# Will this change to a Trainium2 kernel pass its check?

The kernel runs 3 model parts in a row (eva02, sana, gemma270) on the 8 cores of one Trainium2 chip. It is written with Tile and Bass and kept as a source tree under src/, which a build step joins into one file. The check builds it, runs it in the instruction-level simulator with the race detector on, and compares the outputs with a reference. The source before the change passes.

## The change

~~~diff
--- a/src/common/consts.py
+++ b/src/common/consts.py
@@ -15,7 +15,7 @@
     c["eye32"] = c["raw"][:, 0:128]
     c["pair"] = shelf.put("pair", [128, 256], BF16)
     c["eye"], c["swap"] = c["pair"][:, 0:128], c["pair"][:, 128:256]
-    for name, n, dtype in (("ones", 128, BF16), ("ones32", 128, FP32), ("zero", 8, FP32), ("minus_half", 16, FP32), ("spare", 8, FP32)):
+    for name, n, dtype in (("ones", 128, BF16), ("ones32", 128, FP32), ("zero", 8, FP32), ("minus_half", 16, FP32), ("spare", 8, FP32), ("eps_share", 1, FP32)):
         c[name] = shelf.put(name, [128, n], dtype)
     c["hot"] = shelf.put("hot", [128, 4, 128], BF16)
     c["spare_row"] = c["hot"].rearrange("p a b -> p (a b)")
@@ -27,7 +27,7 @@
     m.const["eye32_at"] = batch.all
 def build(m):
     nc, c = m.nc, m.const
-    for name, value in (("ones", 1.0), ("ones32", 1.0), ("zero", 0.0), ("minus_half", -0.5)):
+    for name, value in (("ones", 1.0), ("ones32", 1.0), ("zero", 0.0), ("minus_half", -0.5), ("eps_share", 256e-6 / 640)):
         c["ones_at"] = m.pool.mark(nc.gpsimd.memset(c[name], value))
     m.pool.wait(c["ones_at"])
     m.pool.mark(nc.gpsimd.tensor_tensor(c["spare"][:, 0:1], c["ones32"][:, 0:1], c["minus_half"][:, 0:1], OP.pow))
--- a/src/eva02/attend.py
+++ b/src/eva02/attend.py
@@ -59,11 +59,14 @@
 def run(m, L, cols, after_rows):
     for tile in range(8):
         peaks.find(m, L, 0, tile, 2 * (tile % 3))
+        if tile == 4:
+            peaks.round_peaks(m, L, 0, 0)
+        if tile == 7:
+            peaks.move_peaks(m, L, 0, 0, 6)
         warm.keep(m, 7, 1)
-        if tile == 4:
-            peaks.to_row(m, L, 0, 0, 6)
     peaks.score(m, L, 1, 0, 4)
-    peaks.to_row(m, L, 0, 1, 7)
+    peaks.round_peaks(m, L, 0, 1)
+    peaks.move_peaks(m, L, 0, 1, 7)
     peaks.reduce(m, L, 1, 0, 4, False)
     after_rows()
     scores(m, L, 0)
@@ -75,8 +78,9 @@
             scores(m, L, step + 2)
             peaks.find(m, L, 1, step + 2, 6, False)
         elif step == 6:
-            peaks.to_row(m, L, 1, 0, 6)
-            peaks.to_row(m, L, 1, 1, 7)
+            for half in range(2):
+                peaks.round_peaks(m, L, 1, half)
+                peaks.move_peaks(m, L, 1, half, 6 + half)
             scores(m, L, 8)
         elif step == 7:
             scores(m, L, 9)
--- a/src/eva02/layer.py
+++ b/src/eva02/layer.py
@@ -15,7 +15,7 @@
         m.dve.mark(m.nc.vector.memset(L.zhT[0 : C.OLD, g, C.HID_KT - 1, :], 0.0))
 def begin(m, L):
     L.rstd_at, L.z_at, L.turned, L.hT_at = {}, {}, {}, {0: [], 1: []}
-    L.scored, L.raw_at, L.products_at, L.turn_free, L.turns, L.arm_at, L.row_at, L.peak_at, L.mix_at = {}, {}, {}, [None, None], 0, {}, {}, {}, {}
+    L.scored, L.rounded, L.raw_at, L.products_at, L.turn_free, L.turns, L.arm_at, L.row_at, L.peak_at, L.mix_at = {}, {}, {}, {}, [None, None], 0, {}, {}, {}, {}
     L.p_at, L.p_free = [None] * 3, [None] * 3
 def projections(m, L, cols, strided):
     act, dve = m.act, m.dve
--- a/src/eva02/peaks.py
+++ b/src/eva02/peaks.py
@@ -19,16 +19,18 @@
 def find(m, L, h, tile, pair, whole=True):
     score(m, L, h, tile, pair)
     reduce(m, L, h, tile, pair, whole)
-def to_row(m, L, h, half, bank):
-    tiles = range(half * 4, half * 4 + 4)
+def round_peaks(m, L, h, half):
     four = slice(half * 4, half * 4 + 4)
-    m.dve.wait(L.peak_at[h, tiles[-1]])
+    m.dve.wait(L.peak_at[h, half * 4 + 3])
     first, second = L.peak[:, h, four, 0], L.peak[:, h, four, h]
-    m.pe.wait(m.dve.mark(m.nc.vector.tensor_tensor(L.peak16[:, h, four], first, second, OP.max)))
+    L.rounded[h, half] = m.dve.mark(m.nc.vector.tensor_tensor(L.peak16[:, h, four], first, second, OP.max))
+def move_peaks(m, L, h, half, bank):
+    m.pe.wait(L.rounded[h, half])
     m.bank_wait(bank)
     row = slice(ROW[h], ROW[h] + 1)
-    for i, t in enumerate(tiles):
+    for i in range(4):
         out = m.psum.bank(bank)[row, i * 128 : (i + 1) * 128]
+        t = half * 4 + i
         inst = m.nc.tensor.matmul(out, L.peak16[:, h, t : t + 1], m.const["eye"], start=True, stop=True)
     m.act.wait(m.pe.mark(inst), L.arm_filled)
     mark = m.act.mark(m.nc.scalar.copy(L.arm["q"][row, h, half * 512 : half * 512 + 512], m.psum.bank(bank)[row, :]))
--- a/src/gemma270/attend.py
+++ b/src/gemma270/attend.py
@@ -4,50 +4,37 @@
 ACT = mybir.ActivationFunctionType
 T = C.TILES
 def scores(m, L):
-    t, v = m.nc.tensor, m.nc.vector
+    t = m.nc.tensor
     m.pe.wait(L.q_at, *L.keys_at)
     m.bank_wait(6)
     for b in range(C.SEQS):
-        for tile in range(T):
-            at = (b * T + tile) * 4
+        for tile in range(T + 1):
+            at = (b * (T + 1) + tile) * 4
             for f in range(2):
-                inst = t.matmul(m.psum.bank(6)[:, at : at + 4], L.k[:, b, tile, f, :], L.q16[:, b, f, :], start=f == 0, stop=f == 1)
+                keys = L.k[:, b, tile, f, :] if tile < T else L.k16[:, f, b : b + 1].to_broadcast([128, 128])
+                inst = t.matmul(m.psum.bank(6)[:, at : at + 4], keys, L.q16[:, b, f, :], start=f == 0, stop=f == 1)
     L.s_at = m.pe.mark(inst)
-    m.dve.wait(L.q_at)
-    for b in range(C.SEQS):
-        k = L.k16[:, :, b : b + 1].to_broadcast([128, 2, 4])
-        done = m.dve.mark(v.tensor_tensor(L.prod[:, b, :, :], L.q16[:, b, :, :], k, OP.mult))
-    m.pe.wait(done, m.const["ones_at"])
-    m.bank_wait(5)
-    for f in range(2):
-        inst = t.matmul(m.psum.bank(5, 8).rearrange("p (b h) -> p b h", h=4), m.const["ones32"], L.prod[:, :, f, :], start=f == 0, stop=f == 1)
-    m.dve.wait(m.pe.mark(inst))
-    L.new_at = m.dve.mark(v.tensor_copy(L.s[:, :, T, :], m.psum.bank(5, 8).rearrange("p (b h) -> p b h", h=4)))
-    m.bank_free(L.new_at, 5)
 def softmax(m, L):
     t, v, dve = m.nc.tensor, m.nc.vector, m.dve
-    past = m.psum.bank(6, 2 * T * 4).rearrange("p (b t h) -> p b t h", t=T, h=4)
+    all_scores = m.psum.bank(6, 2 * (T + 1) * 4).rearrange("p (b t h) -> p b t h", t=T + 1, h=4)
     dve.wait(L.s_at)
     peak = L.peak.rearrange("p (b h) -> p b h", h=4)
-    done = dve.mark(v.tensor_reduce(peak, past.rearrange("p b t h -> p b h t"), mybir.AxisListType.X, OP.max))
+    done = dve.mark(v.tensor_reduce(peak, all_scores.rearrange("p b t h -> p b h t"), mybir.AxisListType.X, OP.max))
     m.pe.wait(done)
     m.bank_wait(3)
-    turned = m.psum.bank(3)[0:8, 0:128]
-    dve.wait(m.pe.mark(t.transpose(turned, L.peak, m.const["eye32"])))
+    turned = m.psum.half_words(3)[0:8, 0:128]
+    dve.wait(m.pe.mark(t.transpose(turned, L.peak, m.const["eye"])))
     done = dve.mark(v.tensor_reduce(L.top[0:8, 0:1], turned, mybir.AxisListType.X, OP.max))
     m.bank_free(done, 3)
     dve.wait(done)
-    diag = L.diag[0:8, 5, 0:8]
-    m.pe.wait(dve.mark(v.tensor_scalar(diag, m.const["eye32"][0:8, 0:8], L.top[0:8, 0:1], None, OP.mult)))
+    m.pe.wait(dve.mark(v.tensor_scalar(L.diag16[0:8, :], m.const["eye"][0:8, 0:8], L.top[0:8, 0:1], None, OP.mult)))
     m.bank_wait(7)
-    dve.wait(m.pe.mark(t.matmul(m.psum.bank(7, 8), m.const["ones32"][0:8, :], diag, start=True, stop=True)), L.new_at)
-    top = L.sums.rearrange("p (b h) -> p b h", h=4)
-    done = dve.mark(v.tensor_tensor(top, m.psum.bank(7, 8).rearrange("p (b h) -> p b h", h=4), L.s[:, :, T, :], OP.max))
+    dve.wait(m.pe.mark(t.matmul(m.psum.bank(7, 8), m.const["ones"][0:8, :], L.diag16[0:8, :], start=True, stop=True)))
+    done = dve.mark(v.tensor_copy(L.sums, m.psum.bank(7, 8)))
     m.bank_free(done, 7)
     dve.wait(done)
-    for b in range(2):
-        dve.mark(v.tensor_tensor(L.s[:, b, 0:T, :], past[:, b, :, :], top[:, b, :].unsqueeze(1).to_broadcast([128, T, 4]), OP.subtract))
-    done = dve.mark(v.tensor_tensor(L.s[:, :, T, :], L.s[:, :, T, :], top, OP.subtract))
+    top = L.sums.rearrange("p (b h) -> p b h", h=4).unsqueeze(2).to_broadcast([128, 2, T + 1, 4])
+    done = dve.mark(v.tensor_tensor(L.s, all_scores, top, OP.subtract))
     m.bank_free(done, 6)
     m.act.wait(done)
     flat = "p b t h -> p (b t h)"
@@ -75,6 +62,7 @@
     dve.wait(dve.mark(v.tensor_tensor(total, total, L.p[:, :, T, :], OP.add)))
     over = dve.mark(v.reciprocal(L.top, L.top))
     x = L.qkv[:, 10:12, :]
+    dve.wait(L.v_at)
     for b in range(2):
         vnew = x[:, :, b : b + 1].to_broadcast([128, 2, 4])
         fresh = dve.mark(v.tensor_tensor(L.fresh[:, b, :, :], vnew, L.p[:, b, T, :].unsqueeze(1).to_broadcast([128, 2, 4]), OP.mult))
--- a/src/gemma270/ffn.py
+++ b/src/gemma270/ffn.py
@@ -47,7 +47,9 @@
     m.bank_free(done, 7)
     got = m.exchange.spread("parts", L.parts, flat, [done], repeat="R p c -> S p R c")
     dve.wait(got)
-    L.sum_at = dve.mark(v.tensor_reduce(L.fin.rearrange("p k n -> p (k n)"), L.parts.rearrange("p r c -> p c r"), mybir.AxisListType.X, OP.add))
+    for n in (4, 2):
+        dve.wait(dve.mark(v.tensor_tensor(L.parts[:, 0:n, :], L.parts[:, 0:n, :], L.parts[:, n : 2 * n, :], OP.add)))
+    L.sum_at = dve.mark(v.tensor_tensor(L.fin.rearrange("p k n -> p (k n)"), L.parts[:, 0, :], L.parts[:, 1, :], OP.add))
 def finish(m, L):
     t, v, dve = m.nc.tensor, m.nc.vector, m.dve
     flat = "p k n -> p (k n)"
--- a/src/gemma270/layer.py
+++ b/src/gemma270/layer.py
@@ -2,6 +2,7 @@
 def attention(m, L, y1_at):
     qkv.tokens(m, L, y1_at)
     qkv.project(m, L)
+    qkv.input_norm(m, L)
     qkv.heads(m, L)
     attend.scores(m, L)
     attend.softmax(m, L)
--- a/src/gemma270/plan.py
+++ b/src/gemma270/plan.py
@@ -18,15 +18,16 @@
         self.diag = w.put("diag", [128, 6, 16], FP32)
         self.tmp = w.put("tmp", [128, 80], FP32)
         self.h = w.put("h", [128, C.KT, 2], BF16)
+        self.xsq = w.put("xsq", [128, C.KT, 10], FP32)
         self.qkv = w.put("qkv", [128, 12, 2], FP32)
         self.a = w.put("a", [128, 5, 2, 2], FP32)
         self.b = w.put("b", [128, 5, 2, 2], FP32)
         self.q16 = w.put("q16", [128, 2, 2, 4], BF16)
         self.k16 = w.put("k16", [128, 2, 2], BF16)
-        self.prod = w.put("prod", [128, 2, 2, 4], FP32)
         self.s = w.put("s", [128, 2, C.TILES + 1, 4], FP32)
         self.p = w.put("p", [128, 2, C.TILES + 1, 4], BF16)
-        self.peak = w.put("peak", [128, 8], FP32)
+        self.peak = w.put("peak", [128, 8], BF16)
+        self.diag16 = w.put("diag16", [128, 8], BF16)
         self.top = w.put("top", [128, 8], FP32)
         self.sums = w.put("sums", [128, 8], FP32)
         self.fresh = w.put("fresh", [128, 2, 2, 4], FP32)
--- a/src/gemma270/project.py
+++ b/src/gemma270/project.py
@@ -1,6 +1,7 @@
 from concourse import mybir
 from src.gemma270 import config as C, rms, tables
 OP = mybir.AluOpType
+ACT = mybir.ActivationFunctionType
 def project(m, L):
     t, v, dve = m.nc.tensor, m.nc.vector, m.dve
     w0, w1 = m.stream.use("g_o0"), m.stream.use("g_o1d", 0)
@@ -10,13 +11,14 @@
         for k in range(8):
             w = w0[:, k, :] if k < 5 else w1[:, k - 5, :]
             inst = t.matmul(m.psum.bank(2)[:, 2 * j : 2 * j + 2], w[:, j * 128 : (j + 1) * 128], L.mix[:, k, :], start=k == 0, stop=k == 7)
-    dve.wait(m.pe.mark(inst))
-    y_at = dve.mark(v.tensor_copy(L.y, m.psum.bank(2, 10).rearrange("p (k b) -> p k b", b=2)))
-    m.bank_free(y_at, 2)
-    sq = L.sq[:, 0:10].rearrange("p (k b) -> p k b", b=2)
-    done = rms.square(m, sq, L.y, y_at)
+    summed = m.pe.mark(inst)
+    ps, sq = m.psum.bank(2, 10), L.sq[:, 0:10].rearrange("p (k b) -> p k b", b=2)
+    m.act.wait(summed)
+    done = m.act.mark(m.nc.scalar.activation(L.sq[:, 0:10], ps, ACT.Square, bias=m.const["zero"][:, 0:1]))
     r, ready = rms.rstd(m, L, 2, [sq[:, k, :] for k in range(C.KT)], C.D, 3, done)
-    gained = dve.mark(v.tensor_tensor(L.y, L.y, tables.one_plus(L, 1, 2), OP.mult))
+    dve.wait(summed, done)
+    gained = dve.mark(v.tensor_tensor(L.y, ps.rearrange("p (k b) -> p k b", b=2), tables.one_plus(L, 1, 2), OP.mult))
+    m.bank_free([done, gained], 2)
     dve.wait(gained, ready)
     scaled = dve.mark(v.tensor_tensor(L.y, L.y, r.unsqueeze(1).to_broadcast([128, 5, 2]), OP.mult))
     m.bank_free(scaled, 4)
--- a/src/gemma270/qkv.py
+++ b/src/gemma270/qkv.py
@@ -10,16 +10,9 @@
     for k in range(C.KT):
         inst = t.transpose(ps[:, k, :], L.y1[:, k * 128 : (k + 1) * 128], m.const["eye"])
     m.dve.wait(m.pe.mark(inst))
+    L.h_at = m.dve.mark(v.tensor_tensor(L.h, ps[:, :, order.LAST], tables.one_plus(L, 0, 2), OP.mult))
     L.xT_at = m.dve.mark(v.tensor_copy(L.xT, ps[:, :, order.LAST]))
     m.bank_free(L.xT_at, 0)
-    sq = L.sq[:, 0:10].rearrange("p (k b) -> p k b", b=2)
-    done = rms.square(m, sq, L.xT, L.xT_at)
-    r, ready = rms.rstd(m, L, 0, [sq[:, k, :] for k in range(C.KT)], C.D, 1, done)
-    tmp = L.tmp[:, 0:10].rearrange("p (k b) -> p k b", b=2)
-    gained = m.dve.mark(v.tensor_tensor(tmp, L.xT, tables.one_plus(L, 0, 2), OP.mult))
-    m.dve.wait(ready, gained)
-    L.h_at = m.dve.mark(v.tensor_tensor(L.h, tmp, r.unsqueeze(1).to_broadcast([128, 5, 2]), OP.mult))
-    m.bank_free(L.h_at, 2)
 def project(m, L):
     t = m.nc.tensor
     views = [m.stream.use("g_q0"), m.stream.use("g_q1k", 0), m.stream.use("g_q1k", 1), m.stream.use("g_vg", 0)]
@@ -29,16 +22,26 @@
     for j, (w, i) in enumerate(tiles):
         for k in range(C.KT):
             inst = t.matmul(m.psum.bank(3)[:, 2 * j : 2 * j + 2], w[:, k, i * 128 : (i + 1) * 128], L.h[:, k, :], start=k == 0, stop=k == C.KT - 1)
-    m.dve.wait(m.pe.mark(inst))
-    L.qkv_at = m.dve.mark(m.nc.vector.tensor_copy(L.qkv, m.psum.bank(3, 24).rearrange("p (j b) -> p j b", b=2)))
-    m.bank_free(L.qkv_at, 3)
+    L.projected = m.pe.mark(inst)
+def input_norm(m, L):
+    v, dve = m.nc.vector, m.dve
+    dve.wait(L.xT_at)
+    wide = L.xsq.rearrange("p k (h b) -> p k h b", b=2)
+    x = L.xT.unsqueeze(2).to_broadcast([128, C.KT, 5, 2])
+    L.xsq_at = dve.mark(v.tensor_tensor(wide, x, x, OP.mult))
+    L.r, L.r_at = rms.rstd(m, L, 0, [L.xsq[:, k, 0:2] for k in range(C.KT)], C.D, 1, L.xsq_at)
 def heads(m, L):
     v, dve = m.nc.vector, m.dve
+    dve.wait(L.projected)
+    L.qkv_at = dve.mark(v.tensor_copy(L.qkv, m.psum.bank(3, 24).rearrange("p (j b) -> p j b", b=2)))
     x = L.qkv[:, 0:10, :].rearrange("p (h f) b -> p h f b", f=2)
     sq = L.sq[:, 0:20].rearrange("p (f h b) -> p h f b", f=2, b=2)
+    m.bank_free(L.qkv_at, 3)
     done = rms.square(m, sq, x, L.qkv_at)
-    r, ready = rms.rstd(m, L, 1, [L.sq[:, 10 * f : 10 * f + 10] for f in range(2)], C.HEAD, 4, done)
+    pieces = [(L.sq[:, 10 * f : 10 * f + 10], m.const["ones32"]) for f in range(2)] + [(L.xsq[:, k, :], m.const["eps_share"]) for k in range(C.KT)]
+    r, ready = rms.rstd(m, L, 1, pieces, C.HEAD, 4, done, C.EPS * C.EPS)
     cos = L.rot[:, 0, :, :].unsqueeze(3).to_broadcast([128, 5, 2, 2])
+    dve.wait(L.qkv_at)
     one = dve.mark(v.tensor_tensor(L.a, x, cos, OP.mult))
     for f in range(2):
         sin = L.rot[:, 1, :, f : f + 1].to_broadcast([128, 5, 2])
@@ -52,4 +55,7 @@
         k = dve.mark(v.tensor_tensor(L.k16[:, f, :], L.a[:, 4, f, :], r5[:, 4, :], OP.mult))
     L.q_at = k
     m.bank_free(k, 5)
+    dve.wait(L.r_at)
+    L.v_at = dve.mark(v.tensor_tensor(L.qkv[:, 10:12, :], L.qkv[:, 10:12, :], L.r.unsqueeze(1).to_broadcast([128, 2, 2]), OP.mult))
+    m.bank_free(L.v_at, 2)
 
--- a/src/gemma270/rms.py
+++ b/src/gemma270/rms.py
@@ -4,15 +4,17 @@
 def square(m, out, x, after):
     m.dve.wait(after)
     return m.dve.mark(m.nc.vector.tensor_tensor(out, x, x, OP.mult))
-def rstd(m, L, slot, pieces, width, bank, after):
-    t, v, n = m.nc.tensor, m.nc.vector, pieces[0].shape[1]
+def rstd(m, L, slot, pieces, width, bank, after, eps=C.EPS):
+    t, v = m.nc.tensor, m.nc.vector
+    pieces = [p if isinstance(p, tuple) else (p, m.const["ones32"]) for p in pieces]
+    n = pieces[0][0].shape[1]
     m.pe.wait(after, m.const["ones_at"])
     m.bank_wait(bank)
-    for i, piece in enumerate(pieces):
-        inst = t.matmul(m.psum.bank(bank)[0:n, 0:1], piece, m.const["ones32"][:, 0:1], start=i == 0, stop=i == len(pieces) - 1)
+    for i, (piece, column) in enumerate(pieces):
+        inst = t.matmul(m.psum.bank(bank)[0:n, 0:1], piece, column[:, 0:1], start=i == 0, stop=i == len(pieces) - 1)
     m.dve.wait(m.pe.mark(inst))
     r = L.rstd[0:n, slot : slot + 1]
-    mean = m.dve.mark(v.tensor_scalar(r, m.psum.bank(bank)[0:n, 0:1], 1.0 / width, C.EPS, OP.mult, OP.add))
+    mean = m.dve.mark(v.tensor_scalar(r, m.psum.bank(bank)[0:n, 0:1], 1.0 / width, eps, OP.mult, OP.add))
     m.bank_free(mean, bank)
     m.pool.wait(mean)
     m.dve.wait(m.pool.mark(m.nc.gpsimd.tensor_tensor(r, r, m.const["minus_half"][0:n, 0:1], OP.pow)))
~~~

## Review

Which files under src/ hold the memory placement, the semaphores and the gemma270 layer that the change touches?

~~~text
$ wc -l src/*
    1 src/NAME
  206 src/build.py
   57 src/common/arena.py
  113 src/common/consts.py
   21 src/common/dense.py
   68 src/common/exchange.py
   77 src/common/machine.py
   26 src/common/norm.py
    5 src/common/order.py
   56 src/common/stream.py
   39 src/common/turn.py
    6 src/common/warm.py
   87 src/eva02/attend.py
   10 src/eva02/config.py
   67 src/eva02/ffn.py
   36 src/eva02/hidden.py
   67 src/eva02/layer.py
   33 src/eva02/norm_in.py
   36 src/eva02/peaks.py
   60 src/eva02/plan.py
   36 src/eva02/project.py
   34 src/eva02/qkv.py
   25 src/eva02/rope.py
   46 src/eva02/tokens.py
   87 src/gemma270/attend.py
   10 src/gemma270/cache.py
    8 src/gemma270/config.py
   73 src/gemma270/ffn.py
   14 src/gemma270/layer.py
   69 src/gemma270/plan.py
   27 src/gemma270/project.py
   54 src/gemma270/qkv.py
   23 src/gemma270/rms.py
   15 src/gemma270/tables.py
   13 src/main.py
   13 src/sana/config.py
   58 src/sana/ffn.py
   24 src/sana/layer.py
   36 src/sana/mix.py
   15 src/sana/norm_in.py
   48 src/sana/plan.py
   28 src/sana/project.py
   49 src/sana/qkv.py
   92 src/schedule.py
 1968 total
~~~

The listing showed 44 files, with placement likely in src/common/arena.py, which has 57 lines, and semaphores likely in src/common/machine.py, which has 77 lines. In the second, how do mark, wait, bank_wait and bank_free order instructions?

~~~text
$ cat -n src/common/machine.py | sed -n '1,77p'
1	from contextlib import contextmanager
2	from concourse import mybir
3	from src.common import arena
4	class Lane:
5	    def __init__(self, tc, engine, name):
6	        self.e = engine
7	        self.sem = tc.alloc_semaphore(f"{name}_count")
8	        self.n, self.seen, self.section = 0, {}, None
9	    def enter(self, section):
10	        self.n, self.section = 0, section
11	        self.seen = {k: v for k, v in self.seen.items() if k[1] is None}
12	    def mark(self, inst):
13	        inst.then_inc(self.sem, 1)
14	        self.n += 1
15	        return (self.sem, self.n, self.section)
16	    @property
17	    def so_far(self):
18	        return (self.sem, self.n, self.section)
19	    def wait(self, *marks):
20	        for m in marks:
21	            if isinstance(m, list):
22	                self.wait(*m)
23	            elif m is not None and m[2] in (None, self.section):
24	                sem, value, section = m
25	                key = (id(sem), section)
26	                if self.seen.get(key, 0) < value:
27	                    self.e.wait_ge(sem, value)
28	                    self.seen[key] = value
29	class Batch:
30	    def __init__(self, tc, name):
31	        self.sem = tc.alloc_semaphore(name)
32	        self.n = 0
33	    def add(self, lane, out, in_):
34	        lane.e.dma_start(out=out, in_=in_).then_inc(self.sem, 16)
35	        self.n += 16
36	    @property
37	    def all(self):
38	        return (self.sem, self.n, None)
39	class Machine:
40	    def __init__(self, tc, ins):
41	        nc = tc.nc
42	        self.tc, self.nc, self.ins = tc, nc, ins
43	        self.pe = Lane(tc, nc.tensor, "pe")
44	        self.act = Lane(tc, nc.scalar, "act")
45	        self.dve = Lane(tc, nc.vector, "dve")
46	        self.pool = Lane(tc, nc.gpsimd, "pool")
47	        self.sp = Lane(tc, nc.sync, "sp")
48	        self.lanes = (self.pe, self.act, self.dve, self.pool, self.sp)
49	        self.sbuf = arena.Sbuf(nc)
50	        self.psum = arena.Psum(nc)
51	        self.const = {}
52	        self.stream = None
53	        self.exchange = None
54	    @contextmanager
55	    def section(self, name):
56	        done = {}
57	        for lane in self.lanes:
58	            lane.enter(name)
59	        self.psum.free = [None] * 8
60	        before = {i.name for i in self.nc.all_instructions()}
61	        with self.tc.tile_critical(name=name, done=done):
62	            self.also, self.named = {}, []
63	            yield self
64	            body = [i for i in self.nc.all_instructions() if i.name not in before]
65	            mine = [*self.sbuf.touched(body), self.psum.t[:], *self.named]
66	            for lane in self.lanes[:4]:
67	                if lane.n:
68	                    done[(lane.sem, lane.n)] = mine
69	            for (sem, value, _), tensors in self.also.items():
70	                done[(sem, value)] = tensors
71	    def preload(self, function):
72	        self.nc.scalar.preload_act_table(getattr(mybir.ActivationFunctionType, function))
73	    def bank_wait(self, bank):
74	        self.pe.wait(self.psum.free[bank])
75	    def bank_free(self, mark, *banks):
76	        for b in banks:
77	            self.psum.free[b] = mark
~~~

In src/common/arena.py, how does put place a tensor, and what limits a shelf?

~~~text
$ cat -n src/common/arena.py | sed -n '1,57p'
1	from concourse import mybir
2	FP32, BF16 = mybir.dt.float32, mybir.dt.bfloat16
3	WIDTH = {FP32: 4, BF16: 2}
4	BASE, END = 16512, 228320
5	SLOT_BYTES, SLOTS = 7168, 15
6	REGIONS = {
7	    "const": 10624,
8	    "ring": SLOT_BYTES * SLOTS,
9	    "early": 34816,
10	    "mail": 15680,
11	}
12	REGIONS["work"] = END - BASE - sum(REGIONS.values())
13	def region_start(name):
14	    at = BASE
15	    for key, size in REGIONS.items():
16	        if key == name:
17	            return at
18	        at += size
19	    raise KeyError(name)
20	class Sbuf:
21	    def __init__(self, nc):
22	        self.nc = nc
23	        self.placed = {}
24	        nc.alloc_sbuf_tensor("slab", [128, END - BASE], mybir.dt.uint8)
25	        assert nc.sbuf_base == END, nc.sbuf_base
26	    def place(self, name, shape, dtype, region, offset):
27	        n = WIDTH[dtype]
28	        for d in shape[1:]:
29	            n *= d
30	        assert offset % 32 == 0 and offset + n <= REGIONS[region], f"{name}: {offset}+{n} > {REGIONS[region]}"
31	        at = region_start(region) + offset
32	        self.placed[name] = self.nc.alloc_sbuf_tensor_at(name, list(shape), dtype, offset=at)[:]
33	        return self.placed[name]
34	    def touched(self, instructions):
35	        aps = [getattr(a, "bass_ap", None) for i in instructions for a in (*i.ins, *i.outs)]
36	        names = {a.tensor.name for a in aps if a is not None}
37	        return [t for t in self.placed.values() if t.tensor.name in names]
38	class Shelf:
39	    def __init__(self, sbuf, prefix, region, offset=0):
40	        self.sbuf, self.prefix, self.region, self.at = sbuf, prefix, region, offset
41	    def put(self, name, shape, dtype):
42	        n = WIDTH[dtype]
43	        for d in shape[1:]:
44	            n *= d
45	        t = self.sbuf.place(f"{self.prefix}_{name}", shape, dtype, self.region, self.at)
46	        self.at += -(-n // 32) * 32
47	        return t
48	class Psum:
49	    def __init__(self, nc):
50	        self.t = nc.alloc_psum_tensor("banks", [128, 8, 512], FP32)
51	        self.free = [None] * 8
52	    def bank(self, b, cols=512):
53	        return self.t[:, b, 0:cols]
54	    def banks(self, b, n):
55	        return self.t[:, b : b + n, :]
56	    def half_words(self, b, cols=1024):
57	        return self.t[:, b, :].bitcast(BF16)[:, 0:cols]
~~~

The listing showed src/gemma270/plan.py with 69 lines, where the diff adds xsq and diag16 and removes prod. Which shelf holds these tensors, and how near to its limit is it?

~~~text
$ cat -n src/gemma270/plan.py | sed -n '1,69p'
1	from src.common.arena import BF16, FP32, Shelf
2	from src.common.machine import Batch
3	from src.common.stream import Load
4	from src.gemma270 import config as C
5	class Plan:
6	    def __init__(self, m, y1):
7	        self.y1 = y1
8	        s = m.sbuf
9	        self.k = s.place("g_k", [128, C.SEQS, C.TILES, 2, 128], BF16, "early", 0)
10	        self.v = s.place("g_v", [128, C.SEQS, C.TILES, 2, 128], BF16, "early", 17408)
11	        w = Shelf(s, "g", "work", 35840)
12	        self.one_plus = w.put("one_plus", [128, 20], FP32)
13	        self.gain = w.put("gain", [128, 5, 2], FP32)
14	        self.rot = w.put("rot", [128, 2, 5, 2], FP32)
15	        self.xT = w.put("xT", [128, C.KT, 2], FP32)
16	        self.sq = w.put("sq", [128, 80], FP32)
17	        self.rstd = w.put("rstd", [128, 5], FP32)
18	        self.diag = w.put("diag", [128, 6, 16], FP32)
19	        self.tmp = w.put("tmp", [128, 80], FP32)
20	        self.h = w.put("h", [128, C.KT, 2], BF16)
21	        self.qkv = w.put("qkv", [128, 12, 2], FP32)
22	        self.a = w.put("a", [128, 5, 2, 2], FP32)
23	        self.b = w.put("b", [128, 5, 2, 2], FP32)
24	        self.q16 = w.put("q16", [128, 2, 2, 4], BF16)
25	        self.k16 = w.put("k16", [128, 2, 2], BF16)
26	        self.prod = w.put("prod", [128, 2, 2, 4], FP32)
27	        self.s = w.put("s", [128, 2, C.TILES + 1, 4], FP32)
28	        self.p = w.put("p", [128, 2, C.TILES + 1, 4], BF16)
29	        self.peak = w.put("peak", [128, 8], FP32)
30	        self.top = w.put("top", [128, 8], FP32)
31	        self.sums = w.put("sums", [128, 8], FP32)
32	        self.fresh = w.put("fresh", [128, 2, 2, 4], FP32)
33	        self.mix = w.put("mix", [128, 8, 2], BF16)
34	        self.y = w.put("y", [128, C.KT, 2], FP32)
35	        self.xm = w.put("xm", [128, C.KT, 2], FP32)
36	        self.h2 = w.put("h2", [128, C.KT, C.TOKENS], BF16)
37	        self.gelu = w.put("gelu", [128, 2, C.TOKENS], FP32)
38	        self.hid = w.put("hid", [128, 2, C.TOKENS], BF16)
39	        self.part = w.put("part", [128, C.KT, C.TOKENS], FP32)
40	        self.fin = w.put("fin", [128, C.KT, C.TOKENS], FP32)
41	        self.out16 = w.put("out16", [128, C.KT, C.TOKENS], BF16)
42	        self.rows = w.put("rows", [128, C.D], BF16)
43	        self.all = m.exchange.box("g_all", [128, 8, C.KT, 2], FP32)
44	        self.parts = m.exchange.box("g_parts", [128, 8, C.KT * C.TOKENS], FP32)
45	def cols():
46	    n = lambda x: "gemma270_" + x
47	    return [(n("g_a"), 5), (n("g_a2"), 5), (n("g_m"), 5), (n("g_m2"), 5), (n("g_qn"), 2), (n("g_kn"), 2), (n("cos"), 1), (n("sin"), 1)]
48	def ktiles(w, a, b, rows=None):
49	    lo, hi = rows or (0, w.shape[0])
50	    return w[lo:hi, a:b].rearrange("(k p) n -> p k n", p=128)
51	def loads(ins):
52	    w = {k: ins["gemma270_w_" + k] for k in ("q", "k", "v", "o", "gate", "up", "down")}
53	    return [
54	        Load("g_q0", [(0, [128, 5, 640], ktiles(w["q"], 0, 640))]),
55	        Load("g_q1k", [(0, [128, 5, 384], ktiles(w["q"], 640, 1024)), (1920, [128, 5, 256], ktiles(w["k"], 0, 256))]),
56	        Load("g_vg", [(0, [128, 5, 256], ktiles(w["v"], 0, 256)), (1280, [128, 5, 256], ktiles(w["gate"], 0, 256))]),
57	        Load("g_o0", [(0, [128, 5, 640], ktiles(w["o"], 0, 640, (0, 640)))]),
58	        Load("g_o1d", [(0, [128, 3, 640], ktiles(w["o"], 0, 640, (640, 1024))), (1920, [128, 2, 640], ktiles(w["down"], 0, 640))]),
59	        Load("g_up", [(0, [128, 5, 256], ktiles(w["up"], 0, 256))]),
60	    ]
61	def load_cache(m, L, which, after):
62	    m.sp.wait(*after)
63	    L.kv_at = getattr(L, "kv_at", {})
64	    for n, dst in ((which, getattr(L, which)),):
65	        for b in range(C.SEQS):
66	            batch = Batch(m.tc, f"cache_{n}{b}")
67	            src = m.ins[f"gemma270_{n}_past"][b, 0].rearrange("(t p) (f e) -> p t f e", p=128, f=2)
68	            batch.add(m.sp, dst[:, b, :, :, :].rearrange("p t f e -> p t (f e)"), src.rearrange("p t f e -> p t (f e)"))
69	            L.kv_at[n, b] = batch.all
~~~

The lines showed counting semaphores per engine, a 32-byte rounding Shelf, and the g shelf in work from 35840. Hazards so far: g growth by xsq and diag16, banks 2 and 3 freed late, peak transposed in BF16, waits on xsq, r and summed, the moved eva02 round. The plan gave the tensors but not their users. In the old attention of gemma270, where do L.s, L.prod, L.peak, L.diag and banks 3, 5, 6 and 7 get used, and what follows the softmax?

~~~text
$ cat -n src/gemma270/attend.py | sed -n '1,80p'
1	from concourse import mybir
2	from src.gemma270 import config as C
3	OP = mybir.AluOpType
4	ACT = mybir.ActivationFunctionType
5	T = C.TILES
6	def scores(m, L):
7	    t, v = m.nc.tensor, m.nc.vector
8	    m.pe.wait(L.q_at, *L.keys_at)
9	    m.bank_wait(6)
10	    for b in range(C.SEQS):
11	        for tile in range(T):
12	            at = (b * T + tile) * 4
13	            for f in range(2):
14	                inst = t.matmul(m.psum.bank(6)[:, at : at + 4], L.k[:, b, tile, f, :], L.q16[:, b, f, :], start=f == 0, stop=f == 1)
15	    L.s_at = m.pe.mark(inst)
16	    m.dve.wait(L.q_at)
17	    for b in range(C.SEQS):
18	        k = L.k16[:, :, b : b + 1].to_broadcast([128, 2, 4])
19	        done = m.dve.mark(v.tensor_tensor(L.prod[:, b, :, :], L.q16[:, b, :, :], k, OP.mult))
20	    m.pe.wait(done, m.const["ones_at"])
21	    m.bank_wait(5)
22	    for f in range(2):
23	        inst = t.matmul(m.psum.bank(5, 8).rearrange("p (b h) -> p b h", h=4), m.const["ones32"], L.prod[:, :, f, :], start=f == 0, stop=f == 1)
24	    m.dve.wait(m.pe.mark(inst))
25	    L.new_at = m.dve.mark(v.tensor_copy(L.s[:, :, T, :], m.psum.bank(5, 8).rearrange("p (b h) -> p b h", h=4)))
26	    m.bank_free(L.new_at, 5)
27	def softmax(m, L):
28	    t, v, dve = m.nc.tensor, m.nc.vector, m.dve
29	    past = m.psum.bank(6, 2 * T * 4).rearrange("p (b t h) -> p b t h", t=T, h=4)
30	    dve.wait(L.s_at)
31	    peak = L.peak.rearrange("p (b h) -> p b h", h=4)
32	    done = dve.mark(v.tensor_reduce(peak, past.rearrange("p b t h -> p b h t"), mybir.AxisListType.X, OP.max))
33	    m.pe.wait(done)
34	    m.bank_wait(3)
35	    turned = m.psum.bank(3)[0:8, 0:128]
36	    dve.wait(m.pe.mark(t.transpose(turned, L.peak, m.const["eye32"])))
37	    done = dve.mark(v.tensor_reduce(L.top[0:8, 0:1], turned, mybir.AxisListType.X, OP.max))
38	    m.bank_free(done, 3)
39	    dve.wait(done)
40	    diag = L.diag[0:8, 5, 0:8]
41	    m.pe.wait(dve.mark(v.tensor_scalar(diag, m.const["eye32"][0:8, 0:8], L.top[0:8, 0:1], None, OP.mult)))
42	    m.bank_wait(7)
43	    dve.wait(m.pe.mark(t.matmul(m.psum.bank(7, 8), m.const["ones32"][0:8, :], diag, start=True, stop=True)), L.new_at)
44	    top = L.sums.rearrange("p (b h) -> p b h", h=4)
45	    done = dve.mark(v.tensor_tensor(top, m.psum.bank(7, 8).rearrange("p (b h) -> p b h", h=4), L.s[:, :, T, :], OP.max))
46	    m.bank_free(done, 7)
47	    dve.wait(done)
48	    for b in range(2):
49	        dve.mark(v.tensor_tensor(L.s[:, b, 0:T, :], past[:, b, :, :], top[:, b, :].unsqueeze(1).to_broadcast([128, T, 4]), OP.subtract))
50	    done = dve.mark(v.tensor_tensor(L.s[:, :, T, :], L.s[:, :, T, :], top, OP.subtract))
51	    m.bank_free(done, 6)
52	    m.act.wait(done)
53	    flat = "p b t h -> p (b t h)"
54	    L.p_at = m.act.mark(m.nc.scalar.activation(L.p.rearrange(flat), L.s.rearrange(flat), ACT.Exp, bias=m.const["zero"][:, 0:1], scale=C.SCORE_SCALE))
55	def values(m, L):
56	    t, v, dve = m.nc.tensor, m.nc.vector, m.dve
57	    m.pe.wait(L.p_at, L.kv_at["v", 0], L.kv_at["v", 1])
58	    m.bank_wait(0)
59	    sums = m.psum.bank(0, 8 * T).rearrange("p (b t h) -> p b t h", t=T, h=4)
60	    for b in range(2):
61	        inst = t.matmul(sums[:, b, :, :], m.const["ones"], L.p[:, b, 0:T, :], start=True, stop=True)
62	    summed = m.pe.mark(inst)
63	    m.bank_wait(1)
64	    for b in range(2):
65	        for f in range(2):
66	            at = (b * 2 + f) * 4
67	            for tile in range(T):
68	                inst = t.matmul(m.psum.bank(1)[:, at : at + 4], L.v[:, b, tile, f, :], L.p[:, b, tile, :], start=tile == 0, stop=tile == T - 1)
69	    mixed = m.pe.mark(inst)
70	    dve.wait(summed)
71	    total = L.top.rearrange("p (b h) -> p b h", h=4)
72	    done = dve.mark(v.tensor_reduce(total, sums.rearrange("p b t h -> p b h t"), mybir.AxisListType.X, OP.add))
73	    m.bank_free(done, 0)
74	    dve.wait(done, L.p_at)
75	    dve.wait(dve.mark(v.tensor_tensor(total, total, L.p[:, :, T, :], OP.add)))
76	    over = dve.mark(v.reciprocal(L.top, L.top))
77	    x = L.qkv[:, 10:12, :]
78	    for b in range(2):
79	        vnew = x[:, :, b : b + 1].to_broadcast([128, 2, 4])
80	        fresh = dve.mark(v.tensor_tensor(L.fresh[:, b, :, :], vnew, L.p[:, b, T, :].unsqueeze(1).to_broadcast([128, 2, 4]), OP.mult))
~~~

The diff splits the norm off the projection in qkv.py. In the old file, what are the operand shapes, tiles and waits around bank 3, bank 2, L.h and L.xT?

~~~text
$ cat -n src/gemma270/qkv.py | sed -n '1,54p'
1	from concourse import mybir
2	from src.common import order
3	from src.gemma270 import config as C, rms, tables
4	OP = mybir.AluOpType
5	def tokens(m, L, y1_at):
6	    t, v = m.nc.tensor, m.nc.vector
7	    m.pe.wait(y1_at, m.const["eye_at"])
8	    m.bank_wait(0)
9	    ps = m.psum.half_words(0, 640).rearrange("p (k t) -> p k t", t=128)
10	    for k in range(C.KT):
11	        inst = t.transpose(ps[:, k, :], L.y1[:, k * 128 : (k + 1) * 128], m.const["eye"])
12	    m.dve.wait(m.pe.mark(inst))
13	    L.xT_at = m.dve.mark(v.tensor_copy(L.xT, ps[:, :, order.LAST]))
14	    m.bank_free(L.xT_at, 0)
15	    sq = L.sq[:, 0:10].rearrange("p (k b) -> p k b", b=2)
16	    done = rms.square(m, sq, L.xT, L.xT_at)
17	    r, ready = rms.rstd(m, L, 0, [sq[:, k, :] for k in range(C.KT)], C.D, 1, done)
18	    tmp = L.tmp[:, 0:10].rearrange("p (k b) -> p k b", b=2)
19	    gained = m.dve.mark(v.tensor_tensor(tmp, L.xT, tables.one_plus(L, 0, 2), OP.mult))
20	    m.dve.wait(ready, gained)
21	    L.h_at = m.dve.mark(v.tensor_tensor(L.h, tmp, r.unsqueeze(1).to_broadcast([128, 5, 2]), OP.mult))
22	    m.bank_free(L.h_at, 2)
23	def project(m, L):
24	    t = m.nc.tensor
25	    views = [m.stream.use("g_q0"), m.stream.use("g_q1k", 0), m.stream.use("g_q1k", 1), m.stream.use("g_vg", 0)]
26	    tiles = [(views[0], i) for i in range(5)] + [(views[1], i) for i in range(3)] + [(views[2], i) for i in range(2)] + [(views[3], i) for i in range(2)]
27	    m.pe.wait(L.h_at)
28	    m.bank_wait(3)
29	    for j, (w, i) in enumerate(tiles):
30	        for k in range(C.KT):
31	            inst = t.matmul(m.psum.bank(3)[:, 2 * j : 2 * j + 2], w[:, k, i * 128 : (i + 1) * 128], L.h[:, k, :], start=k == 0, stop=k == C.KT - 1)
32	    m.dve.wait(m.pe.mark(inst))
33	    L.qkv_at = m.dve.mark(m.nc.vector.tensor_copy(L.qkv, m.psum.bank(3, 24).rearrange("p (j b) -> p j b", b=2)))
34	    m.bank_free(L.qkv_at, 3)
35	def heads(m, L):
36	    v, dve = m.nc.vector, m.dve
37	    x = L.qkv[:, 0:10, :].rearrange("p (h f) b -> p h f b", f=2)
38	    sq = L.sq[:, 0:20].rearrange("p (f h b) -> p h f b", f=2, b=2)
39	    done = rms.square(m, sq, x, L.qkv_at)
40	    r, ready = rms.rstd(m, L, 1, [L.sq[:, 10 * f : 10 * f + 10] for f in range(2)], C.HEAD, 4, done)
41	    cos = L.rot[:, 0, :, :].unsqueeze(3).to_broadcast([128, 5, 2, 2])
42	    one = dve.mark(v.tensor_tensor(L.a, x, cos, OP.mult))
43	    for f in range(2):
44	        sin = L.rot[:, 1, :, f : f + 1].to_broadcast([128, 5, 2])
45	        two = dve.mark(v.tensor_tensor(L.b[:, :, f, :], x[:, :, 1 - f, :], sin, OP.mult))
46	    dve.wait(one, two)
47	    both = dve.mark(v.tensor_tensor(L.a, L.a, L.b, OP.add))
48	    dve.wait(both, ready)
49	    r5 = r.rearrange("p (h b) -> p h b", b=2)
50	    for f in range(2):
51	        q = dve.mark(v.tensor_tensor(L.q16[:, :, f, :].rearrange("p b h -> p h b"), L.a[:, 0:4, f, :], r5[:, 0:4, :], OP.mult))
52	        k = dve.mark(v.tensor_tensor(L.k16[:, f, :], L.a[:, 4, f, :], r5[:, 4, :], OP.mult))
53	    L.q_at = k
54	    m.bank_free(k, 5)
~~~

The diff shows only part of rms.py. In the whole helper, which bank and which scratch tile does rstd use after the pow, and what does it return as the ready mark?

~~~text
$ cat -n src/gemma270/rms.py | sed -n '1,23p'
1	from concourse import mybir
2	from src.gemma270 import config as C
3	OP = mybir.AluOpType
4	def square(m, out, x, after):
5	    m.dve.wait(after)
6	    return m.dve.mark(m.nc.vector.tensor_tensor(out, x, x, OP.mult))
7	def rstd(m, L, slot, pieces, width, bank, after):
8	    t, v, n = m.nc.tensor, m.nc.vector, pieces[0].shape[1]
9	    m.pe.wait(after, m.const["ones_at"])
10	    m.bank_wait(bank)
11	    for i, piece in enumerate(pieces):
12	        inst = t.matmul(m.psum.bank(bank)[0:n, 0:1], piece, m.const["ones32"][:, 0:1], start=i == 0, stop=i == len(pieces) - 1)
13	    m.dve.wait(m.pe.mark(inst))
14	    r = L.rstd[0:n, slot : slot + 1]
15	    mean = m.dve.mark(v.tensor_scalar(r, m.psum.bank(bank)[0:n, 0:1], 1.0 / width, C.EPS, OP.mult, OP.add))
16	    m.bank_free(mean, bank)
17	    m.pool.wait(mean)
18	    m.dve.wait(m.pool.mark(m.nc.gpsimd.tensor_tensor(r, r, m.const["minus_half"][0:n, 0:1], OP.pow)))
19	    diag = L.diag[0:n, slot, 0:n]
20	    m.pe.wait(m.dve.mark(v.tensor_scalar(diag, m.const["eye32"][0:n, 0:n], r, None, OP.mult)))
21	    m.bank_wait(bank + 1)
22	    out = m.psum.bank(bank + 1, n)
23	    return out, m.pe.mark(t.matmul(out, m.const["ones32"][0:n, :], diag, start=True, stop=True))
~~~

The g shelf begins at work offset 35840 and the regions give work 211808 minus 168640, so 43168 bytes. The g plan sizes depend on constants that were not printed. In the config file of gemma270, what are TILES, KT, TOKENS, EPS, HEAD and D?

~~~text
$ grep -rnE ' = ' src/gemma270/config.py
1:D, HEADS, HEAD, FFN_OWN = 640, 4, 256, 256
2:PAST = 2176
3:SEQS, CORES = 2, 8
4:EPS = 1e-6
5:KT = D // 128
6:TILES = PAST // 128
7:SCORE_SCALE = 0.0625
8:TOKENS = SEQS * CORES
~~~

The plan gives the g shelf an end of 35840+5440=41280 before and 41472 after the change, since xsq adds 224, diag16 adds 32 and prod takes 64 away. The diff turns to_row into round_peaks and move_peaks. In the old src/eva02/peaks.py, which banks, engines and marks do score, reduce and to_row use?

~~~text
$ cat -n src/eva02/peaks.py | sed -n '1,36p'
1	from concourse import mybir
2	OP = mybir.AluOpType
3	ROW = (64, 0)
4	def score(m, L, h, tile, pair):
5	    q, k = L.arm["q"], L.arm["k"]
6	    for half in range(2):
7	        m.pe.wait(L.arm_at["q", tile // 4], L.arm_at["k", half])
8	        m.bank_wait(pair + half)
9	        rhs = k[:, h, half * 512 : half * 512 + 512]
10	        inst = m.nc.tensor.matmul(m.psum.bank(pair + half), q[:, h, tile * 128 : (tile + 1) * 128], rhs, start=True, stop=True)
11	        L.scored[h, tile, half] = m.pe.mark(inst)
12	def reduce(m, L, h, tile, pair, whole):
13	    for half in range(1 if whole else 2):
14	        m.dve.wait(L.scored[h, tile, 1 if whole else half])
15	        src = m.psum.banks(pair, 2).rearrange("p a b -> p (a b)") if whole else m.psum.bank(pair + half)
16	        mark = m.dve.mark(m.nc.vector.tensor_reduce(L.peak[:, h, tile, half : half + 1], src, mybir.AxisListType.X, OP.max))
17	        m.bank_free(mark, *((pair, pair + 1) if whole else (pair + half,)))
18	    L.peak_at[h, tile] = mark
19	def find(m, L, h, tile, pair, whole=True):
20	    score(m, L, h, tile, pair)
21	    reduce(m, L, h, tile, pair, whole)
22	def to_row(m, L, h, half, bank):
23	    tiles = range(half * 4, half * 4 + 4)
24	    four = slice(half * 4, half * 4 + 4)
25	    m.dve.wait(L.peak_at[h, tiles[-1]])
26	    first, second = L.peak[:, h, four, 0], L.peak[:, h, four, h]
27	    m.pe.wait(m.dve.mark(m.nc.vector.tensor_tensor(L.peak16[:, h, four], first, second, OP.max)))
28	    m.bank_wait(bank)
29	    row = slice(ROW[h], ROW[h] + 1)
30	    for i, t in enumerate(tiles):
31	        out = m.psum.bank(bank)[row, i * 128 : (i + 1) * 128]
32	        inst = m.nc.tensor.matmul(out, L.peak16[:, h, t : t + 1], m.const["eye"], start=True, stop=True)
33	    m.act.wait(m.pe.mark(inst), L.arm_filled)
34	    mark = m.act.mark(m.nc.scalar.copy(L.arm["q"][row, h, half * 512 : half * 512 + 512], m.psum.bank(bank)[row, :]))
35	    m.bank_free(mark, bank)
36	    L.row_at[h, half] = mark
~~~

The new move of half 0 sits at tile 7 and takes bank 6. In the old src/eva02/attend.py, which waits and reads use banks 6 and 7, row_at and the arm tile between tile 4 and the first scores?

~~~text
$ cat -n src/eva02/attend.py | sed -n '1,80p'
1	from concourse import mybir
2	from src.common import warm
3	from src.eva02 import peaks
4	OP = mybir.AluOpType
5	ACT = mybir.ActivationFunctionType
6	SUM_BANKS = {0: (4, 5), 1: (6, 7)}
7	def scores(m, L, step):
8	    h, tile = divmod(step, 8)
9	    pair = 2 * (step % 2)
10	    for half in range(2):
11	        m.pe.wait(L.row_at[h, half])
12	        m.bank_wait(pair + half)
13	        lhs = L.arm["k"][:, h, tile * 128 : (tile + 1) * 128]
14	        inst = m.nc.tensor.matmul(m.psum.bank(pair + half), lhs, L.arm["q"][:, h, half * 512 : half * 512 + 512], start=True, stop=True)
15	    m.act.wait(m.pe.mark(inst), L.p_free[step % 3])
16	    src = m.psum.banks(pair, 2).rearrange("p a b -> p (a b)")
17	    mark = m.act.mark(m.nc.scalar.activation(L.p[:, step % 3, :], src, ACT.Exp, bias=m.const["zero"][:, 0:1], scale=0.125))
18	    m.bank_free(mark, pair, pair + 1)
19	    L.p_at[step % 3] = mark
20	def values(m, L, step):
21	    h, tile = divmod(step, 8)
22	    m.pe.wait(L.p_at[step % 3], L.va_at)
23	    for q in range(8):
24	        bank = SUM_BANKS[h][q // 4]
25	        first = tile == 0 and q % 4 == 0
26	        if first:
27	            m.bank_wait(bank)
28	        out = m.psum.bank(bank)[:, (q % 4) * 65 : (q % 4) * 65 + 65]
29	        lhs = L.p[:, step % 3, q * 128 : (q + 1) * 128]
30	        inst = m.nc.tensor.matmul(out, lhs, L.va[:, tile, h, 0:65], start=first, stop=tile == 7, skip_group_check=True)
31	    L.p_free[step % 3] = m.pe.mark(inst)
32	def divide(m, L, h):
33	    v, dve = m.nc.vector, m.dve
34	    dve.wait(L.p_free[(h * 8 + 7) % 3])
35	    for half in range(2):
36	        bank = SUM_BANKS[h][half]
37	        src = m.psum.bank(bank, 260).rearrange("p (q e) -> p q e", e=65)
38	        over = L.over[:, h, half * 4 : half * 4 + 4]
39	        dve.wait(dve.mark(v.reciprocal(over, src[:, :, 64])))
40	        dst = L.mix[:, half * 4 : half * 4 + 4, h * 64 : h * 64 + 64]
41	        L.mix_at[h, half] = dve.mark(v.tensor_tensor(dst, src[:, :, 0:64], over.unsqueeze(2).to_broadcast([128, 4, 64]), OP.mult))
42	        m.bank_free(L.mix_at[h, half], bank)
43	def turn_mix(m, L, cols):
44	    L.mixT_at = []
45	    for half, lane in ((0, m.act), (1, m.dve)):
46	        m.pe.wait(L.mix_at[0, half], L.mix_at[1, half])
47	        m.bank_wait(half)
48	        ps = m.psum.half_words(half, 512)
49	        for i in range(4):
50	            inst = m.nc.tensor.transpose(ps[:, i * 128 : (i + 1) * 128], L.mix[:, half * 4 + i, :], m.const["eye"])
51	        lane.wait(m.pe.mark(inst))
52	        dst, bias = L.mixT[:, half * 512 : half * 512 + 512], cols.col("eva02_b_v", 0)
53	        if lane is m.act:
54	            inst = m.nc.scalar.activation(dst, ps, ACT.Identity, bias=bias, scale=1.0)
55	        else:
56	            inst = m.nc.vector.tensor_scalar(dst, ps, bias, None, OP.add)
57	        L.mixT_at.append(lane.mark(inst))
58	        m.bank_free(L.mixT_at[-1], half)
59	def run(m, L, cols, after_rows):
60	    for tile in range(8):
61	        peaks.find(m, L, 0, tile, 2 * (tile % 3))
62	        warm.keep(m, 7, 1)
63	        if tile == 4:
64	            peaks.to_row(m, L, 0, 0, 6)
65	    peaks.score(m, L, 1, 0, 4)
66	    peaks.to_row(m, L, 0, 1, 7)
67	    peaks.reduce(m, L, 1, 0, 4, False)
68	    after_rows()
69	    scores(m, L, 0)
70	    scores(m, L, 1)
71	    peaks.find(m, L, 1, 1, 6, False)
72	    for step in range(16):
73	        values(m, L, step)
74	        if step < 6:
75	            scores(m, L, step + 2)
76	            peaks.find(m, L, 1, step + 2, 6, False)
77	        elif step == 6:
78	            peaks.to_row(m, L, 1, 0, 6)
79	            peaks.to_row(m, L, 1, 1, 7)
80	            scores(m, L, 8)
~~~

The diff shows project.py only in part. Does the old file wait for bank 2, and what does it read or write after the norm that the later release of bank 2 concerns?

~~~text
$ cat -n src/gemma270/project.py | sed -n '1,27p'
1	from concourse import mybir
2	from src.gemma270 import config as C, rms, tables
3	OP = mybir.AluOpType
4	def project(m, L):
5	    t, v, dve = m.nc.tensor, m.nc.vector, m.dve
6	    w0, w1 = m.stream.use("g_o0"), m.stream.use("g_o1d", 0)
7	    m.pe.wait(L.mix_at)
8	    m.bank_wait(2)
9	    for j in range(C.KT):
10	        for k in range(8):
11	            w = w0[:, k, :] if k < 5 else w1[:, k - 5, :]
12	            inst = t.matmul(m.psum.bank(2)[:, 2 * j : 2 * j + 2], w[:, j * 128 : (j + 1) * 128], L.mix[:, k, :], start=k == 0, stop=k == 7)
13	    dve.wait(m.pe.mark(inst))
14	    y_at = dve.mark(v.tensor_copy(L.y, m.psum.bank(2, 10).rearrange("p (k b) -> p k b", b=2)))
15	    m.bank_free(y_at, 2)
16	    sq = L.sq[:, 0:10].rearrange("p (k b) -> p k b", b=2)
17	    done = rms.square(m, sq, L.y, y_at)
18	    r, ready = rms.rstd(m, L, 2, [sq[:, k, :] for k in range(C.KT)], C.D, 3, done)
19	    gained = dve.mark(v.tensor_tensor(L.y, L.y, tables.one_plus(L, 1, 2), OP.mult))
20	    dve.wait(gained, ready)
21	    scaled = dve.mark(v.tensor_tensor(L.y, L.y, r.unsqueeze(1).to_broadcast([128, 5, 2]), OP.mult))
22	    m.bank_free(scaled, 4)
23	    dve.wait(scaled)
24	    done = dve.mark(v.tensor_tensor(L.xm, L.xT, L.y, OP.add))
25	    L.all_at = m.exchange.spread(
26	        "xm", L.all.rearrange("p r k b -> p r (k b)"), L.xm.rearrange("p k b -> p (k b)"), [done], repeat="R p c -> S p R c"
27	    )
~~~

The diff sums L.parts in place and shows the parts box read after spread. In exchange.py, how does spread wait for all senders, and can a peer write or an own send still touch L.parts when the in-place adds run?

~~~text
$ grep -rnE . src/common/exchange.py
1:from concourse.replica_groups import get_cc_xor_peer_info, get_hbm_peer
2:from src.common.arena import FP32, WIDTH
3:ARMS, CORES = 128, 8
4:ENGINES = 8
5:def route_to_first(logical):
6:    peer = get_cc_xor_peer_info(logical, logical % CORES)
7:    mask, kept = peer.peer_dma_mask, 0
8:    for bit in range(16):
9:        if mask >> bit & 1 and kept.bit_count() < ENGINES:
10:            kept |= 1 << bit
11:    assert kept.bit_count() == ENGINES
12:    return peer.peer_pid, peer.peer_routing_id, kept
13:class Exchange:
14:    PAIR_ENGINES = 16
15:    def __init__(self, m):
16:        self.m = m
17:        self.at = 0
18:        self.sent = {}
19:    def box(self, name, shape, dtype):
20:        n = WIDTH[dtype]
21:        for d in shape[1:]:
22:            n *= d
23:        t = self.m.sbuf.place(name, shape, dtype, "mail", self.at)
24:        self.at += -(-n // 32) * 32
25:        return t
26:    def semaphores(self, name):
27:        return self.m.tc.alloc_semaphore(f"{name}_there"), self.m.tc.alloc_semaphore(f"{name}_here")
28:    def spread(self, name, out, in_, after, **pattern):
29:        m = self.m
30:        there, here = self.semaphores(name)
31:        m.pool.wait(*after)
32:        m.nc.gpsimd.remote_dma_broadcast_einops(out, in_, remote_sem=there, local_sem=here, **pattern)
33:        self.sent[name] = (here, m.nc.gpsimd.remote_dma_broadcast_local_sem_inc, None)
34:        return (there, 16, None)
35:    def hello(self):
36:        out = self.box("hello", [128, 8, 2], FP32)
37:        return self.spread("hello", out, self.m.const["zero"][:, 0:2], [self.m.const["ones_at"]], repeat="R p c -> S p R c")
38:    def to_peer(self, name, out, in_, after):
39:        m, g = self.m, self.m.nc.gpsimd
40:        there, here = self.semaphores(name)
(68 lines in all)
~~~

Parts is written by one spread whose mark is a count of 16. Still open: any library rule on a stationary operand with step 0. Does the changed kernel pass the check?

## Verdict

1. The change reorders gemma270 norm and projection, moves the products of its newest-key score from the vector engine to the tensor engine, rounds peaks to BF16, sums parts in place and splits eva02 to_row.
2. Memory: the g shelf ends at 41472 of 43168. Closed.
3. Input norm: h_at precedes the projection. The head norm adds 256e-6/640 times the input's sum of squares to the head's sum before the division by 256, and EPS squared after it; in the mean this is the old epsilon divided by r squared. V is scaled under r_at and read after v_at; bank 2 is released by v_at. Closed.
4. Softmax: the same rounded peak is subtracted everywhere, so it cancels. Bank 6 holds 144 columns; s_at covers them. Bank 3 waits for qkv_at. Closed.
5. Project: ACT waits summed; gained waits summed and done; both release bank 2.
6. Parts: the adds follow got, each waits for the one before, and one spread writes the box. Closed.
7. eva02: half 0 of head 0 is moved to row 64 at tile 7, before scores waits row_at; rounded guards peak16; bank 6 is outside pairs 0 to 5. Closed.
8. The weightiest risk is the stationary operand with step 0: no line read forbids or allows it. It stays open, likely harmless. Outcome: passes.

Forecast: passes.

## The check

~~~text
tile_stack_eva02_sana_gemma270.py: 42 modules, 1813 lines
Relative error of output 0 in the simulator: 4.703e-03
Relative error of output 1 in the simulator: 4.272e-03
Relative error of output 2 in the simulator: 5.644e-03
1 passed
~~~

## What the pass rests on

The check answered that the kernel passes, with relative errors of 4.703e-03, 4.272e-03 and 5.644e-03. The changed project.py moves the square of the output projection to ACT, straight from bank 2. What does the check say when ACT no longer waits for the matmuls that fill that bank?

In src/gemma270/project.py, m.act.wait(summed) guards the read of bank 2 by the ACT Square, which the change put in place of a copy and a square on the vector engine. The mark summed belongs to the last of the output projection matmuls. No other ACT wait in the lines read of this section stands ahead of Square, so without it ACT can read bank 2 while the tensor engine writes it. The wait of dve on summed and done comes after that read. The run should fail with a data race on the PSUM bank.

~~~diff
--- a/src/gemma270/project.py
+++ b/src/gemma270/project.py
@@ -13,7 +13,6 @@
             inst = t.matmul(m.psum.bank(2)[:, 2 * j : 2 * j + 2], w[:, j * 128 : (j + 1) * 128], L.mix[:, k, :], start=k == 0, stop=k == 7)
     summed = m.pe.mark(inst)
     ps, sq = m.psum.bank(2, 10), L.sq[:, 0:10].rearrange("p (k b) -> p k b", b=2)
-    m.act.wait(summed)
     done = m.act.mark(m.nc.scalar.activation(L.sq[:, 0:10], ps, ACT.Square, bias=m.const["zero"][:, 0:1]))
     r, ready = rms.rstd(m, L, 2, [sq[:, k, :] for k in range(C.KT)], C.D, 3, done)
     dve.wait(summed, done)
~~~

PSUM bank conflict: worker 1 should raise PsumBankConflict in the run, naming the ACT Square's read of the PSUM tensor banks in bank 2 against an output projection matmul in src/gemma270/project.py. The build itself should succeed.

~~~text
tile_stack_eva02_sana_gemma270.py: 42 modules, 1812 lines
E   concourse.bass_interp.WorkerRaceCondition: Worker process crashed during simulation: 1 (exit code 1), 2 (exit code 1), 3 (exit code 1), 4 (exit code 1), 5 (exit code 1), 6 (exit code 1), 7 (exit code 1), 8 (exit code 1)
E   Worker 1 raised bass_rust.PsumBankConflict: PSUM bank conflict (core 0): Activation READ(banks) and the earlier PE WRITE(banks) both use PSUM bank 2, partitions 0-31, and nothing orders them: the earlier instruction is PE instruction #1517 and engine Activation is only synchronized with PE instructions through #1506. Two engines may not access one 2048-byte PSUM bank within the same 32-partition quadrant at the same time, reads included and whether or not their bytes overlap (here partitions 0-127 on PE and 0-127 on Activation): the bank is one single-ported RAM per partition and the hardware does not arbitrate. On trn2 the NEFF runs to completion and NRT reports TRAINIUM_NC_ERROR_TYPE_PSUM_COLLISION (NRT_EXEC_COMPLETED_WITH_ERR, code 1004), a colliding read can return corrupted data and a colliding Activation or DVE write is mostly dropped; measured for every pairing of a PE write, an Activation read or write and a DVE read or write in one block, clean across quadrants and across banks. Order the two with a semaphore wait, or put them on different banks. (neuron-cc's scheduler f
E   Prior Instruction I-4957 :  PE Matmult out=[dt.float32@banks_set+1026:[[4096, 128], [1, 2]]] in=[dt.bfloat16@timed_kernel/g_mix_178_set+4:[[16, 128], [1, 2]], dt.bfloat16@timed_kernel/ring_94_set+26496:[[53760, 128], [1, 128]]] start_tensor_calc=False stop_tensor_calc=False tile_size=(128, 128) tile_position=(0, 0)  layer=timed_kernel
E   Current Instruction I-4987 : ACT Activation wait:S[pe_count]>=196 out=[dt.float32@timed_kernel/g_sq_160_set:[[80, 128], [1, 10]]] in=[dt.float32@banks_set+1024:[[4096, 128], [1, 10]], dt.float32@timed_kernel/c_zero_194_set:[[8, 128], [1, 1]], 1, 0] func=ActivationFunctionType.Square  update:S[act_count]++1 layer=timed_kernel
E   Prior WRITE AP: PhysicalAccessPattern(ap=[[4096, 128], [1, 2]], offset=1026, dtype=dt.float32, dynamic_ap_info=None, memref='banks', memsetref='banks_set', shape_register=None, bass_ap=None)
E   Current READ AP: PhysicalAccessPattern(ap=[[4096, 128], [1, 10]], offset=1024, dtype=dt.float32, dynamic_ap_info=None, memref='banks', memsetref='banks_set', shape_register=None, bass_ap=None)
E   Prior Instruction Traceback:
E     File "test_sim_stack_eva02_sana_gemma270.py", line 1161, in test_tile_stack_eva02_sana_gemma270
E       _rtest()
E     File "test_sim_stack_eva02_sana_gemma270.py", line 867, in test_tile_stack_eva02_sana_gemma270
E       _ret = tile_stack_eva02_sana_gemma270_kernel(tc, ins, outs)
E     File "src/main.py:13, in tile_stack_eva02_sana_gemma270_kernel
E       schedule__program(tc, ins, outs)
E     File "src/schedule.py:90, in schedule__program
E       gemma270_layer__rest(m, G)
E     File "src/gemma270/layer.py:11, in gemma270_layer__rest
E       gemma270_project__project(m, L)
E     File "src/gemma270/project.py:13, in gemma270_project__project
E       inst = t.matmul(m.psum.bank(2)[:, 2 * j : 2 * j + 2], w[:, j * 128 : (j + 1) * 128], L.mix[:, k, :], start=k == 0, stop=k == 7)
E   Current Instruction Traceback:
E     File "test_sim_stack_eva02_sana_gemma270.py", line 1161, in test_tile_stack_eva02_sana_gemma270
E       _rtest()
E     File "test_sim_stack_eva02_sana_gemma270.py", line 867, in test_tile_stack_eva02_sana_gemma270
E       _ret = tile_stack_eva02_sana_gemma270_kernel(tc, ins, outs)
E     File "src/main.py:13, in tile_stack_eva02_sana_gemma270_kernel
E       schedule__program(tc, ins, outs)
E     File "src/schedule.py:90, in schedule__program
E       gemma270_layer__rest(m, G)
E     File "src/gemma270/layer.py:11, in gemma270_layer__rest
E       gemma270_project__project(m, L)
E     File "src/gemma270/project.py:16, in gemma270_project__project
E       done = m.act.mark(m.nc.scalar.activation(L.sq[:, 0:10], ps, gemma270_project__ACT.Square, bias=m.const["zero"][:, 0:1]))
E   (The other workers' errors are in this exception's `raised`, and on stderr.)
1 failed
~~~

## Why

In src/gemma270/project.py the changed kernel lets ACT square the output projection straight from PSUM bank 2, and m.act.wait(summed) puts that read after the last projection matmul. With the wait the check passed. With that one line removed, worker 1 raised PsumBankConflict: nothing ordered the Square's read of bank 2 and PE instruction #1517, a matmul of line 13, since ACT was synchronized with PE only through #1506. The runs do not isolate the input norm, softmax, parts or eva02 edits, which passed only together. In these runs, the source before the change included, the kernels whose first read of the projection in bank 2 followed a wait on its last matmul passed, and the one whose ACT read lacked that wait failed.

Read before the verdict: src/common/machine.py:1-77, src/common/arena.py:1-57, src/gemma270/plan.py:1-69, src/gemma270/attend.py:1-80, src/gemma270/qkv.py:1-54, src/gemma270/rms.py:1-23, src/eva02/peaks.py:1-36, src/eva02/attend.py:1-80, src/gemma270/project.py:1-27.
